# Will this change to a Trainium2 kernel pass its check?

The kernel runs 3 model parts in a row (dcn, ernie, nllbd) on the 8 cores of one Trainium2 chip. It is written with Tile and Bass and kept as a source tree under src/, which a build step joins into one file. The check builds it, runs it in the instruction-level simulator with the race detector on, and compares the outputs with a reference. The source before the change passes.

## The change

~~~diff
--- a/src/common/exchange.py
+++ b/src/common/exchange.py
@@ -8,33 +8,45 @@
 DIE = 4
 MASKS = (0x000F, 0x00F0, 0x0F00, 0xF000)
 ARMS = 256
+LATEST = 4
 class Exchange:
     def __init__(self, k, cc):
-        self.k, self.cc, self.free = k, cc, list(cc.sems)
+        self.k, self.cc, self.free, self.reading = k, cc, list(cc.sems), []
+    def _semaphores(self):
+        self.settle(LATEST)
+        return self.free.pop(0), self.free.pop(0)
+    def settle(self, keep=0):
+        while len(self.reading) > keep:
+            sem, inc, src = self.reading.pop(0)
+            self.cc.wait_inc(sem, inc, acquire_for_writing=[src], block_collective=True)
     def _send(self, dst, src, **how):
-        sem = self.free.pop(0)
-        inc = self.cc.remote_dma_broadcast_einops(dst, src, remote_sem=sem, **how)
+        sem, read = self._semaphores()
+        inc = self.cc.remote_dma_broadcast_einops(dst, src, remote_sem=sem, local_sem=read, **how)
+        self.reading.append((read, self.k.nc.gpsimd.remote_dma_broadcast_local_sem_inc, src))
         self.cc.wait_inc(sem, inc, acquire=[dst])
     def gather(self, dst, src, pattern=GATHER, **sizes):
         self._send(dst, src, repeat=pattern, **({"sizes": sizes} if sizes else {}))
     def scatter(self, dst, src, pattern=SCATTER, **sizes):
         self._send(dst, src, rearrange=pattern, **({"sizes": sizes} if sizes else {}))
-    def _to_die(self, dst, part):
-        sem = self.free.pop(0)
+    def _to_die(self, dst, part, src):
+        sem, read = self._semaphores()
         for arm in self.k.tc.SwitchCoreId([mybir.EngineType.Pool], n=ARMS):
             me, transfers = arm.logical % DIE, []
             for mate in range(DIE):
                 peer = get_cc_xor_peer_info(arm.logical, me ^ mate, node_id_4=arm.node_id_4)
                 to = bass.Dst(dst[:, me, :], rid=peer.peer_routing_id, pnc=peer.peer_pid, write_sem=sem.sem)
                 transfers.append(bass.RemoteDMATransfer(dma_engine_mask=MASKS[mate], src=part(mate), dst=to))
-            self.cc.remote_dma_fused(transfers)
-        self.cc.wait_inc(sem, 16, acquire=[dst])
+            self.cc.remote_dma_fused(transfers, local_sem=read)
+        self.reading.append((read, 16, src[:]))
+        self.cc.wait_inc(sem, 16, acquire=[dst[:]])
     def die_scatter(self, dst, src):
-        self._to_die(dst, lambda mate: src[:, mate, :])
+        self._to_die(dst, lambda mate: src[:, mate, :], src)
     def die_gather(self, dst, src):
-        self._to_die(dst, lambda mate: src)
+        self._to_die(dst, lambda mate: src[:], src)
 @contextmanager
 def opened(k, transfers, outs, dies_only=False):
-    with k.tc.collective(replica_groups=GROUP, sems=transfers, shared_outs=outs, alternate_barrier_sems=dies_only) as cc:
-        yield Exchange(k, cc)
+    with k.tc.collective(replica_groups=GROUP, sems=2 * transfers, shared_outs=outs, alternate_barrier_sems=dies_only) as cc:
+        ex = Exchange(k, cc)
+        yield ex
+        ex.settle()
 
--- a/src/dcn/cross.py
+++ b/src/dcn/cross.py
@@ -10,7 +10,7 @@
         acc = k.arena.bank("acc", [P, 512], F32)
         accumulate(k, acc[:], [(w[:, c, P * q : P * (q + 1)], x[:, c, :]) for c in range(8)])
         out = by_owner(z[:, :, P * q : P * (q + 1)])
-        k.nc.scalar.activation(out, split(acc[:]), ACT.Identity, bias=bias[:, q : q + 1])
+        mark(k, "z", k.nc.scalar.activation(out, split(acc[:]), ACT.Identity, bias=bias[:, q : q + 1]))
     ex.die_scatter(k.arena["dcn.z_all"], z)
 def begin(k):
     z, x0, x1 = k.arena["dcn.z_all"][:].rearrange("p r (q t) -> p (r q) t", q=2), k.arena["dcn.x"], k.arena["dcn.x1"]
--- a/src/dcn/plan.py
+++ b/src/dcn/plan.py
@@ -4,23 +4,23 @@
 COLUMNS = [("dcn_b_c0", 2), ("dcn_b_d1", 4), ("dcn_b_d2", 8)]
 ROWS = [[("dcn_b_c1", 0)], [("dcn_b_c2", 0)], [("dcn_b_d3", 0)], [("dcn_b_n", 0)], [("dcn_g_n", 0)]]
 LOADS = [
-    Load("dcn.w_c0", "dcn_w_c0", (P, 8, 256), "dcn.x", "dcn.deep1"),
+    Load("dcn.w_c0", "dcn_w_c0", (P, 8, 256), "start", "dcn.deep1"),
     Load("dcn.w_d1", "dcn_w_d1", (P, 8, 512), "dcn.x", "dcn.deep1", parts=2),
     Load("dcn.w_d2", "dcn_w_d2", (P, 4, 1024), "dcn.x", "dcn.deep2"),
     Load("dcn.w_c1", "dcn_w_c1", (P, 8, 1024), "dcn.x", "dcn.cross1", parts=2),
-    Load("dcn.w_c2", "dcn_w_c2", (P, 8, 1024), "dcn.x", "dcn.out", parts=2),
-    Load("dcn.w_d3", "dcn_w_d3", (P, 8, 1024), "dcn.x", "dcn.out", parts=2),
+    Load("dcn.w_c2", "dcn_w_c2", (P, 8, 1024), "dcn.deep1", "dcn.out", parts=2, after="z"),
+    Load("dcn.w_d3", "dcn_w_d3", (P, 8, 1024), "dcn.deep1", "dcn.out", parts=2),
 ]
 BUFFERS = [b for load in LOADS for b in load.buffers()] + [
     Buf("dcn.x", (P, 1024), "start", "dcn.out"),
     Buf("dcn.xT", (P, 8, P), "start", "dcn.cross1"),
-    Buf("dcn.z", (P, 4, 256), "dcn.deep1", "dcn.cross1"),
+    Buf("dcn.z", (P, 4, 256), "dcn.deep1", "dcn.out"),
     Buf("dcn.z_all", (P, 4, 256), "start", "dcn.cross1"),
     *(Buf(f"dcn.x_die{b}", (P, 1024), "start", "dcn.x") for b in range(4)),
     Buf("dcn.xT_die", (P, 8, 512), "dcn.x", "dcn.deep1"),
     Buf("dcn.h1T", (P, 4, 512), "dcn.deep1", "dcn.deep2"),
-    Buf("dcn.part0", (P, 4, 512), "dcn.deep2", "dcn.cross1"),
-    Buf("dcn.part1", (P, 4, 512), "dcn.deep2", "dcn.cross1"),
+    Buf("dcn.part0", (P, 4, 512), "dcn.deep2", "dcn.out"),
+    Buf("dcn.part1", (P, 4, 512), "dcn.deep2", "dcn.out"),
     Buf("dcn.part_all0", (P, 4, 512), "start", "dcn.out"),
     Buf("dcn.part_all1", (P, 4, 512), "start", "dcn.out"),
     Buf("dcn.h2T", (P, 8, P), "dcn.out", "dcn.out"),
--- a/src/dcn/x.py
+++ b/src/dcn/x.py
@@ -1,9 +1,10 @@
 import concourse.bass as bass
 from src.common.evac import copy
+from src.common.exchange import DIE
 from src.common.matmul import turn_chunks
 from src.common.shapes import P
 def load_die(k):
-    die = k.nc.sync.partition_id() // 4
+    die = k.nc.sync.partition_id() // DIE
     for g in range(8):
         dst = k.arena[f"dcn.x_die{g // 2}"][64 * (g % 2) : 64 * (g % 2 + 1), :]
         k.nc.sync.dma_start(out=dst, in_=k.ins["dcn_x"][bass.ds(die * 64 + P * g, 64), :])
--- a/src/ernie/plan.py
+++ b/src/ernie/plan.py
@@ -5,40 +5,41 @@
 COLUMNS = [("ernie_g_a", 8), ("ernie_g_m", 8)]
 ROWS = []
 LOADS = [
-    Load("ernie.w_q", "ernie_w_q", (P, 8, 256), "dcn.cross1", "ernie.attn2", after="c1"),
-    Load("ernie.w_k", "ernie_w_k", (P, 8, P), "dcn.cross1", "ernie.attn2", after="c1"),
-    Load("ernie.w_v", "ernie_w_v", (P, 8, P), "dcn.cross1", "ernie.attn2", after="c1"),
+    Load("ernie.w_q", "ernie_w_q", (P, 8, 256), "dcn.cross1", "ernie.ffn0", after="c1"),
+    Load("ernie.w_k", "ernie_w_k", (P, 8, P), "dcn.cross1", "ernie.ffn0", after="c1"),
+    Load("ernie.w_v", "ernie_w_v", (P, 8, P), "dcn.cross1", "ernie.ffn0", after="c1"),
     Load("ernie.w_o", "ernie_w_o", (P, 2, 1024), "dcn.cross1", "ernie.attn2", after="c1"),
     Load("ernie.w_gate", "ernie_w_gate", (P, 8, 384), "dcn.cross1", "ernie.ffn2", after="c1"),
     Load("ernie.w_up", "ernie_w_up", (P, 8, 384), "dcn.cross1", "ernie.ffn2", after="c1"),
     Load("ernie.w_down", "ernie_w_down", (P, 3, 1024), "dcn.cross1", "ernie.ffn2", after="c1"),
 ]
-WOVEN = ("nllbd.memory", "ernie.attn0", "ernie.attn1")
+LAST = "ernie.out2"
+WOVEN = ("nllbd.memory", "ernie.attn0", "ernie.ffn0")
 BUFFERS = [b for load in LOADS for b in load.buffers()] + [
     Buf("ernie.angles", (P, 2, 6, 64), "start", "dcn.deep2"),
     *(Buf(f"ernie.angles{i}", (P, 6, 64, 2), "dcn.deep2", "dcn.deep2") for i in range(2)),
-    Buf("ernie.cos", (P, TOKENS), "dcn.deep2", "ernie.attn2"),
-    Buf("ernie.sin", (P, TOKENS), "dcn.deep2", "ernie.attn2"),
+    Buf("ernie.cos", (P, TOKENS), "dcn.deep2", "ernie.ffn0"),
+    Buf("ernie.sin", (P, TOKENS), "dcn.deep2", "ernie.ffn0"),
     Buf("ernie.x", (P, 8, P), "dcn.hand", "ernie.mid2"),
     Buf("ernie.kT", (P, TOKENS), "ernie.attn0", "ernie.attn2"),
     Buf("ernie.v", (P, 6, P), "ernie.attn0", "ernie.attn2"),
 ]
 for b in range(BLOCKS):
     BUFFERS += [
-        Buf(f"ernie.raw{b}", (P, 4, 256), WOVEN[b], f"ernie.attn{b}"),
+        Buf(f"ernie.raw{b}", (P, 4, 256), WOVEN[b], WOVEN[b] if b == 2 else f"ernie.attn{b}"),
         Buf(f"ernie.q{b}", (P, 2, 256), WOVEN[b], f"ernie.attn{b}"),
         Buf(f"ernie.mix{b}", (P, 2, 256), f"ernie.attn{b}", f"ernie.attn{b}"),
         *(Buf(f"ernie.probs{b}{h}", (P, 256 * b + 256), f"ernie.attn{b}", f"ernie.attn{b}") for h in range(2)),
         *(Buf(f"ernie.probsT{b}{l}", (P, 2 * b + 2, 2, P), f"ernie.attn{b}", f"ernie.attn{b}") for l in range(2)),
-        Buf(f"ernie.in{b}", (P, 256), "dcn.hand", f"ernie.attn{b}"),
+        Buf(f"ernie.in{b}", (P, 256), "dcn.hand", "ernie.ffn0"),
         Buf(f"ernie.in_all{b}", (P, 8, 256), "dcn.hand", f"ernie.attn{b}"),
-        Buf(f"ernie.o_send{b}", (P, 8, 256), f"ernie.attn{b}", f"ernie.mid{b}"),
+        Buf(f"ernie.o_send{b}", (P, 8, 256), f"ernie.attn{b}", LAST if b else "ernie.ffn0"),
         Buf(f"ernie.o_all{b}", (P, 8, 256), "dcn.hand", f"ernie.mid{b}"),
         Buf(f"ernie.mid{b}", (P, 256), f"ernie.mid{b}", f"ernie.out{b}", F32),
-        Buf(f"ernie.h{b}", (P, 256), f"ernie.mid{b}", f"ernie.ffn{b}"),
+        Buf(f"ernie.h{b}", (P, 256), f"ernie.mid{b}", LAST),
         Buf(f"ernie.h_all{b}", (P, 8, 256), "dcn.hand", f"ernie.ffn{b}"),
-        Buf(f"ernie.d_send{b}", (P, 8, 256), f"ernie.ffn{b}", f"ernie.out{b}"),
+        Buf(f"ernie.d_send{b}", (P, 8, 256), f"ernie.ffn{b}", LAST),
         Buf(f"ernie.d_all{b}", (P, 8, 256), "dcn.hand", f"ernie.out{b}"),
-        Buf(f"ernie.y{b}", (32, 1024), f"ernie.out{b}", f"ernie.out{b}"),
+        Buf(f"ernie.y{b}", (32, 1024), f"ernie.out{b}", LAST),
     ]
 
--- a/src/schedule.py
+++ b/src/schedule.py
@@ -12,12 +12,13 @@
 from src.nllbd import memory
 ORDER = [
     ("start", "dcn.x"), ("dcn.deep1",), ("dcn.deep2",), ("dcn.cross1",), ("dcn.out",), ("dcn.hand",), ("nllbd.memory",), ("ernie.attn0",),
-    ("ernie.attn1", "ernie.mid0"), ("ernie.attn2", "ernie.ffn0", "ernie.mid1"),
-    ("ernie.out0", "ernie.ffn1", "ernie.mid2", "ernie.out1", "ernie.ffn2", "ernie.out2", "nllbd.self", "nllbd.self_out",
+    ("ernie.attn1", "ernie.mid0"), ("ernie.ffn0", "ernie.mid1"),
+    ("ernie.attn2", "ernie.out0", "ernie.ffn1", "ernie.mid2", "ernie.out1", "ernie.ffn2", "ernie.out2", "nllbd.self", "nllbd.self_out",
      "nllbd.cross", "nllbd.cross_out", "nllbd.ffn", "nllbd.out"),
 ]
 def _start(k):
     k.nc.scalar.preload_act_table_set("natural_log_exp_and_others")
+    k.stream.advance("start")
     dcn_x.load_die(k)
     k.vec.load(k.nc.scalar)
     rope.load(k)
@@ -30,6 +31,7 @@
         dcn_x.turn_die(k)
         k.vec.turn()
         cross.first(k, ex)
+        at("dcn.deep1")
         deep.first(k)
         dcn_x.turn_own(k)
         deep.second(k, ex)
@@ -51,7 +53,8 @@
     at("dcn.hand")
     with opened(k, len(_received(k)), _received(k)) as ex:
         hand.send(k, ex, ss)
-        hand.gather(k, ex, 1)
+        for j in range(3):
+            hand.gather(k, ex, j)
         at("nllbd.memory")
         run(qkv.block(k, 0))
         at("ernie.attn0")
@@ -67,19 +70,17 @@
         _second_block(k, ex, w)
         _third_block(k, ex, w)
         w.add(n=nllbd.layer(k, ex, at))
-        w.play("ama mam aqaqa oooO")
+        w.play("am am am aq aq A O")
         at("ernie.attn1")
-        w.play("qqQ bmbM b xb X bB ttT")
-        hand.gather(k, ex, 0)
-        w.play("fff r")
+        w.play("q Q b m b M x b X b B T")
+        k.late.turn()
+        hand.gather(k, ex, 3)
+        w.play("f")
         at("ernie.ffn0")
-        w.play("fffF rrrR yY")
-        k.late.turn()
+        w.play("ff r fffF rr R y Y")
         w.play("pP")
-        hand.gather(k, ex, 2)
         at("ernie.out0")
-        w.play("cc n gc n c n g n c n C n gg uu n uU gG n z n Z n vvv n s n S n vv n v V n h n H nnN")
-        hand.gather(k, ex, 3)
+        w.play("cc n g n c n n c n c n gg C n uu U g n g n n g n n G n Z n s S n vv n v n v n vv V n h H N")
         w.finish()
 def _second_block(k, ex, w):
     w.add(
~~~

## Review

Nothing has been read yet beyond the diff. The diff reorders the phases in src/schedule.py and the weave strings, so the first question is how the schedule advances phases, opens collectives and adds the woven strands, and which letter of a string runs which generator.

~~~text
$ cat -n src/schedule.py | sed -n '1,80p'
1	from src.common import consts
2	from src.common.exchange import opened
3	from src.common.fibers import Weave, run
4	from src.common.shapes import BF16
5	from src.dcn import cross, deep, hand
6	from src.dcn import out as dcn_out
7	from src.dcn import x as dcn_x
8	from src.ernie import attention, attn_out, ffn, mid, qkv, rope
9	from src.ernie import out as ernie_out
10	from src.ernie.config import BLOCKS
11	from src.nllbd import flow as nllbd
12	from src.nllbd import memory
13	ORDER = [
14	    ("start", "dcn.x"), ("dcn.deep1",), ("dcn.deep2",), ("dcn.cross1",), ("dcn.out",), ("dcn.hand",), ("nllbd.memory",), ("ernie.attn0",),
15	    ("ernie.attn1", "ernie.mid0"), ("ernie.attn2", "ernie.ffn0", "ernie.mid1"),
16	    ("ernie.out0", "ernie.ffn1", "ernie.mid2", "ernie.out1", "ernie.ffn2", "ernie.out2", "nllbd.self", "nllbd.self_out",
17	     "nllbd.cross", "nllbd.cross_out", "nllbd.ffn", "nllbd.out"),
18	]
19	def _start(k):
20	    k.nc.scalar.preload_act_table_set("natural_log_exp_and_others")
21	    dcn_x.load_die(k)
22	    k.vec.load(k.nc.scalar)
23	    rope.load(k)
24	    k.stream.advance("dcn.x")
25	    consts.build(k)
26	    dcn_x.load_own(k)
27	def _dcn(k, at):
28	    received = [k.arena[f"dcn.{n}"][:] for n in ("z_all", "part_all0", "part_all1")]
29	    with opened(k, len(received), received, dies_only=True) as ex:
30	        dcn_x.turn_die(k)
31	        k.vec.turn()
32	        cross.first(k, ex)
33	        deep.first(k)
34	        dcn_x.turn_own(k)
35	        deep.second(k, ex)
36	        rope.tables(k)
37	        cross.begin(k)
38	        dcn_out.gain(k)
39	        run(cross.second(k))
40	        at("dcn.cross1")
41	        for half in range(2):
42	            deep.reduce(k, half)
43	        return dcn_out.output(k, cross.third(k))
44	def _received(k):
45	    names = ["nllbd.x"] + [f"nllbd.{n}_all" for n in ("mix", "o", "cmix", "co", "part", "sum")]
46	    names += [f"ernie.{n}_all{b}" for n in ("in", "o", "h", "d") for b in range(BLOCKS)]
47	    return [k.arena[n][:] for n in names] + [t[:, :] for t in (*k.y0_all, *k.y1_all)]
48	def _layers(k, at, ss):
49	    k.y0_all = [k.nc.dram_tensor(f"y0_all{j}", [256, 1024], BF16) for j in range(hand.PIECES)]
50	    k.y1_all = [k.nc.dram_tensor(f"y1_all{b}", [256, 1024], BF16) for b in range(BLOCKS)]
51	    at("dcn.hand")
52	    with opened(k, len(_received(k)), _received(k)) as ex:
53	        hand.send(k, ex, ss)
54	        hand.gather(k, ex, 1)
55	        at("nllbd.memory")
56	        run(qkv.block(k, 0))
57	        at("ernie.attn0")
58	        k.late.load(k.nc.sync)
59	        w = Weave(
60	            m=memory.keys_values(k),
61	            a=attention.block(k, 0),
62	            o=attn_out.block(k, ex, 0),
63	            x=mid.block(k, ex, 0),
64	            f=ffn.block(k, ex, 0),
65	            p=ernie_out.block(k, ex, 0),
66	        )
67	        _second_block(k, ex, w)
68	        _third_block(k, ex, w)
69	        w.add(n=nllbd.layer(k, ex, at))
70	        w.play("ama mam aqaqa oooO")
71	        at("ernie.attn1")
72	        w.play("qqQ bmbM b xb X bB ttT")
73	        hand.gather(k, ex, 0)
74	        w.play("fff r")
75	        at("ernie.ffn0")
76	        w.play("fffF rrrR yY")
77	        k.late.turn()
78	        w.play("pP")
79	        hand.gather(k, ex, 2)
80	        at("ernie.out0")
~~~

The schedule shows that strings of letters drive generators and that phases advance through at and k.stream.advance, but not how either works. Following k.stream.advance, at and the after markers in the diff: where are stream, mark, advance, late and the arena defined and used?

~~~text
$ grep -rnE 'mark\(|def advance|class |def at|stream|def (opened|finish|play|bank)|k\.late|after=|ORDER' src
src/main.py:4:from src.common.stream import Stream
src/main.py:12:from src.schedule import ORDER, run_all
src/main.py:20:    last = ORDER[-1][-1]
src/main.py:28:        k = Kernel(tc, ins, outs, Arena(sbuf, psum, bufs, ORDER), work)
src/main.py:30:        k.late = Vectors(k, "late", nllbd_plan.COLUMNS, nllbd_plan.ROWS)
src/main.py:31:        k.stream = Stream(k, LOADS)
src/ernie/plan.py:3:from src.common.stream import Load
src/ernie/plan.py:8:    Load("ernie.w_q", "ernie_w_q", (P, 8, 256), "dcn.cross1", "ernie.attn2", after="c1"),
src/ernie/plan.py:9:    Load("ernie.w_k", "ernie_w_k", (P, 8, P), "dcn.cross1", "ernie.attn2", after="c1"),
src/ernie/plan.py:10:    Load("ernie.w_v", "ernie_w_v", (P, 8, P), "dcn.cross1", "ernie.attn2", after="c1"),
src/ernie/plan.py:11:    Load("ernie.w_o", "ernie_w_o", (P, 2, 1024), "dcn.cross1", "ernie.attn2", after="c1"),
src/ernie/plan.py:12:    Load("ernie.w_gate", "ernie_w_gate", (P, 8, 384), "dcn.cross1", "ernie.ffn2", after="c1"),
src/ernie/plan.py:13:    Load("ernie.w_up", "ernie_w_up", (P, 8, 384), "dcn.cross1", "ernie.ffn2", after="c1"),
src/ernie/plan.py:14:    Load("ernie.w_down", "ernie_w_down", (P, 3, 1024), "dcn.cross1", "ernie.ffn2", after="c1"),
src/ernie/ffn.py:25:    mark(k, f"ffn{b}", k.last)
src/ernie/qkv.py:17:        mark(k, f"qkv{b}", inst)
src/nllbd/norm.py:10:    gain, bias = k.late.column(f"nllbd_g_{which}"), k.late.column(f"nllbd_b_{which}")
src/nllbd/norm.py:21:    w, b = k.weight(weight), k.late.column(bias)
src/nllbd/plan.py:3:from src.common.stream import Load
src/nllbd/plan.py:14:    Load("nllbd.w_q", "nllbd_w_q", (P, 8, P), "ernie.attn0", "nllbd.self", after="qkv0"),
src/nllbd/plan.py:15:    Load("nllbd.w_k", "nllbd_w_k", (P, 8, P), "ernie.attn0", "nllbd.self", after="qkv0"),
src/nllbd/plan.py:16:    Load("nllbd.w_v", "nllbd_w_v", (P, 8, P), "ernie.attn0", "nllbd.self", after="qkv0"),
src/nllbd/plan.py:17:    Load("nllbd.w_o", "nllbd_w_o", (P, 8, P), "ernie.attn0", "nllbd.self_out", after="qkv0"),
src/nllbd/plan.py:18:    Load("nllbd.w_cq", "nllbd_w_cq", (P, 8, P), "ernie.attn0", "nllbd.cross", after="qkv0"),
src/nllbd/plan.py:19:    Load("nllbd.w_co", "nllbd_w_co", (P, 8, P), "ernie.attn0", "nllbd.cross_out", after="qkv0"),
src/nllbd/plan.py:20:    Load("nllbd.w_up", "nllbd_w_up", (P, 8, 512), "ernie.ffn0", "nllbd.ffn", after="ffn0"),
src/nllbd/plan.py:21:    Load("nllbd.w_down", "nllbd_w_down", (P, 4, 1024), "ernie.ffn0", "nllbd.ffn", after="ffn0"),
src/nllbd/self_attn.py:16:    nc.scalar.activation(kT[:], acc[:], ACT.Identity, bias=k.late.column("nllbd_b_k"))
src/nllbd/self_attn.py:18:    pairs = [(s[:, :ROWS], r) for s, r in k.late.row_term(["nllbd_b_v"], 0, P)]
src/nllbd/ffn.py:8:    wu, wd, bias = k.weight("nllbd.w_up"), k.weight("nllbd.w_down"), k.late.column("nllbd_b_up")
src/nllbd/attn_out.py:7:    pairs = [(s[:, :ROWS], r) for s, r in k.late.row_term([f"nllbd_b_{name}"], 0, P)]
src/nllbd/attend.py:6:def attend(k, out, kT, values, tile, causal):
src/nllbd/out.py:7:    pairs = [(s[:, :ROWS], r) for s, r in k.late.row_term(["nllbd_b_down"], 0, P)]
src/schedule.py:13:ORDER = [
src/schedule.py:24:    k.stream.advance("dcn.x")
src/schedule.py:58:        k.late.load(k.nc.sync)
src/schedule.py:77:        k.late.turn()
src/schedule.py:103:    at = lambda stage: k.stream.advance(stage)
src/dcn/cross.py:26:        mark(k, "c1", nc.vector.tensor_mul(t[:], acc[:], x0[:, at]))
src/dcn/plan.py:3:from src.common.stream import Load
(60 lines in all)
~~~

The grep listed the loads that carry an after marker (c1, qkv0, ffn0), which the diff extends with z; it named src/common/stream.py as the home of Stream and Load but did not show the rules. How does Stream place and gate a load?

~~~text
$ cat -n src/common/stream.py | sed -n '1,70p'
1	from dataclasses import dataclass
2	from src.common.arena import Buf
3	from src.common.order import wait_for
4	RING = 16
5	@dataclass(frozen=True)
6	class Load:
7	    name: str
8	    source: str
9	    shape: tuple
10	    at: str
11	    last: str
12	    parts: int = 1
13	    after: str = ""
14	    first: int = 0
15	    def buffers(self):
16	        p, chunks, width = self.shape
17	        return [Buf(f"{self.name}.{i}", (p, chunks // self.parts, width), self.at, self.last) for i in range(self.parts)]
18	class Weight:
19	    def __init__(self, k, load):
20	        self.tiles = [k.arena[b.name] for b in load.buffers()]
21	        self.step = load.shape[1] // load.parts
22	    def __getitem__(self, at):
23	        rows, c, columns = at
24	        return self.tiles[c // self.step][rows, c % self.step, columns]
25	class Stream:
26	    def __init__(self, k, loads):
27	        self.k, self.loads, self.count = k, {x.name: x for x in loads}, 0
28	        self.ring = [k.tc.alloc_semaphore(f"stream{i}") for i in range(RING)]
29	    def weight(self, name):
30	        return Weight(self.k, self.loads[name])
31	    def advance(self, stage):
32	        for load in self.loads.values():
33	            if load.at == stage:
34	                self._issue(load)
35	    def _issue(self, load):
36	        k = self.k
37	        src = k.ins[load.source].rearrange("(c p) n -> p c n", p=load.shape[0])
38	        step = load.shape[1] // load.parts
39	        for i, buf in enumerate(load.buffers()):
40	            dst, sem = k.arena[buf.name], self.ring[self.count % RING]
41	            self.count += 1
42	            with k.tc.tile_critical(name=f"load_{self.count}", done={(sem, 16): [dst[:]]}) as section:
43	                k.nc.sync.dma_start(out=dst[:], in_=src[:, load.first + step * i : load.first + step * (i + 1), :]).then_inc(sem, 16)
44	            if load.after:
45	                wait_for(k, section, load.after)
~~~

The schedule listing left open how k.arena, k.last, weight and mark work; src/main.py:28 builds Kernel and Arena. What do the kernel object and its helpers do?

~~~text
$ cat -n src/common/kernel.py | sed -n '1,60p'
1	SINGLE = ("stats", "moments", "keys", "values", "yT", "gate512", "exp512", "silu512", "gate256", "exp256", "silu256", "hidden0", "hidden1", "hidden2")
2	class Kernel:
3	    def __init__(self, tc, ins, outs, arena, work):
4	        self.tc, self.nc, self.ins, self.outs = tc, tc.nc, ins, outs
5	        self.arena, self.work = arena, work
6	        self.count, self.marks = 0, {}
7	    def weight(self, name):
8	        return self.stream.weight(name)
9	    def tmp(self, shape, dtype, tag):
10	        self.count += 1
11	        return self.work.tile(list(shape), dtype, tag=tag, name=f"{tag}_{self.count}", bufs=1 if tag in SINGLE else 2)
~~~

Kernel.tmp gives fourteen tags one buffer and the others two, so interleaved generators may contend, and Stream gates a load through wait_for. A changed weave meets slots, PSUM banks and placement. How does Arena place buffers?

~~~text
$ grep -rnE '^ *(def|class|return|yield|if|for|while|self|raise|with|else|assert|[a-z_, ]+ =|k\.|w\.)|next\(' src/common/arena.py
15:class Buf:
22:    def size(self):
23:        return -(-nbytes(self.shape, self.dtype) // 32) * 32
24:def _slack(placed, lo, hi, first, last):
25:    slack = 99
26:    for o, size, f, l in placed:
27:        if o < hi and lo < o + size:
28:            gap = max(first - l, f - last)
29:            if gap <= 0:
30:                return None
31:            slack = min(slack, gap)
32:    return slack
33:def _place(bufs, at, limit, rest):
34:    placed, out = [], {}
35:    for b in bufs:
36:        first, last = at[b.first], at[b.last]
37:        assert first <= last, b
38:        spots = []
39:        for o in sorted({0} | {o + size for o, size, _, _ in placed}):
40:            slack = _slack(placed, o, o + b.size, first, last)
41:            if slack is not None:
45:    return out, max(bufs, key=lambda b: out[b.name] + b.size)
46:def solve(bufs, order, limit=ARENA_BYTES, rounds=60):
47:    at = {s: i for i, stages in enumerate(order) for s in stages}
48:    for rest in RESTS:
49:        todo = sorted(bufs, key=lambda b: (-b.size, at[b.first], b.name))
50:        for _ in range(rounds):
51:            out, top = _place(todo, at, limit, rest)
52:            if out[top.name] + top.size <= limit:
53:                return out
56:    raise AssertionError(f"the arena is too small: {top.name} ends at {out[top.name] + top.size}")
57:class Arena:
58:    def __init__(self, sbuf, psum, bufs, order):
59:        self.sbuf, self.psum = sbuf, psum
60:        self.bufs = {b.name: b for b in bufs}
61:        self.offsets = solve(bufs, order)
62:        self.tiles, self.turn = {}, {}
63:    def __getitem__(self, name):
64:        if name not in self.tiles:
65:            b = self.bufs[name]
(46 lines in all)
~~~

The arena code decides which buffers share bytes, and the arena search ran over that file alone. Following the weave strings of the diff, which tags of k.tmp and which PSUM banks does each ernie strand take, in what order, and where does it yield?

~~~text
$ grep -rnE 'yield|tmp\(|bank\(|^def |softmax|ex\.' src/ernie
src/ernie/rope.py:3:def load(k):
src/ernie/rope.py:6:def tables(k):
src/ernie/rope.py:12:def turn(k, out, raw, ps, b):
src/ernie/rope.py:17:    from_raw, from_ps = k.tmp([P, n, 256], BF16, "rope_a"), k.tmp([P, n, 256], BF16, "rope_b")
src/ernie/mid.py:5:def block(k, ex, b):
src/ernie/mid.py:9:    acc = k.arena.bank("aux", [P, 8, 32], F32)
src/ernie/mid.py:12:    sq = k.tmp([P, 256], BF16, "square")
src/ernie/mid.py:15:    gained = k.tmp([P, 8, 32], F32, "normed")
src/ernie/mid.py:18:    yield
src/ernie/mid.py:19:    ss = k.arena.bank("aux", [P, 32], F32)
src/ernie/mid.py:21:    scale = k.tmp([P, 32], F32, "scale32")
src/ernie/mid.py:24:    ex.gather(k.arena[f"ernie.h_all{b}"][:], hT[:])
src/ernie/attention.py:4:from src.common.softmax import exponentials, scaled_identity
src/ernie/attention.py:6:def _scores(k, q, l, tile):
src/ernie/attention.py:8:    s = k.arena.bank("wide", [P, 1024], F32) if n > 512 else k.arena.bank("score", [P, 512], F32)
src/ernie/attention.py:15:def _turned(k, out, probs, total, tile, head):
src/ernie/attention.py:19:        ps = k.arena.bank("tp", [P, n, P], F32)
src/ernie/attention.py:23:def block(k, b):
src/ernie/attention.py:37:        acc = k.arena.bank("aux", [P, HEADS, P], F32)
src/ernie/attention.py:41:    yield
src/ernie/attention.py:43:    yield
src/ernie/attention.py:45:    yield
src/ernie/attention.py:47:    yield
src/ernie/attention.py:49:    yield
src/ernie/ffn.py:6:def _silu(k, gate):
src/ernie/ffn.py:8:    g, e, out = (k.tmp([P, n], t, name) for t, name in ((F32, f"gate{n}"), (F32, f"exp{n}"), (BF16, f"silu{n}")))
src/ernie/ffn.py:15:def block(k, ex, b):
src/ernie/ffn.py:18:    hid = [k.tmp([P, 256], BF16, f"hidden{j}") for j in range(3)]
src/ernie/ffn.py:20:        acc = k.arena.bank("dense", [P, 2, 8, 32], F32)
src/ernie/ffn.py:26:    yield
src/ernie/ffn.py:30:    yield
src/ernie/ffn.py:34:    yield
src/ernie/ffn.py:37:        acc = k.arena.bank("dense", [P, 2, 8, 32], F32)
src/ernie/ffn.py:43:            yield
src/ernie/ffn.py:44:    ex.scatter(k.arena[f"ernie.d_all{b}"][:], send[:])
src/ernie/attn_out.py:4:def block(k, ex, b):
src/ernie/attn_out.py:8:        acc = k.arena.bank("dense", [P, 2, 256], F32)
src/ernie/attn_out.py:15:            yield
src/ernie/attn_out.py:16:    ex.scatter(k.arena[f"ernie.o_all{b}"][:], send[:])
src/ernie/qkv.py:6:def block(k, b):
(53 lines in all)
~~~

The lists showed Arena refusing overlapping phase spans where buffers share bytes, attention.block(k, b) yielding five times and taking wide, score, tp and aux banks. Which tiles does attention.block hold across each yield, and what comes between?

~~~text
$ cat -n src/ernie/attention.py | sed -n '1,52p'
1	from src.common.evac import copy
2	from src.common.matmul import accumulate
3	from src.common.shapes import F32, P
4	from src.common.softmax import exponentials, scaled_identity
5	from src.ernie.config import HEADS, SCALE
6	def _scores(k, q, l, tile):
7	    n, kT = P * (tile + 1), k.arena["ernie.kT"]
8	    s = k.arena.bank("wide", [P, 1024], F32) if n > 512 else k.arena.bank("score", [P, 512], F32)
9	    for lo in range(0, n, 512):
10	        hi = min(n, lo + 512)
11	        k.nc.tensor.matmul(s[:, lo:hi], q[:, P * l : P * (l + 1)], kT[:, lo:hi], start=True, stop=hi < n)
12	        if hi == n:
13	            k.nc.tensor.matmul(s[:, n - P : n], k.arena["ident"][:], k.arena["mask"][:], start=False, stop=True)
14	    return s[:, :n]
15	def _turned(k, out, probs, total, tile, head):
16	    diag = scaled_identity(k, total, P)
17	    for r0 in range(0, tile + 1, 4):
18	        n = min(4, tile + 1 - r0)
19	        ps = k.arena.bank("tp", [P, n, P], F32)
20	        for r in range(n):
21	            accumulate(k, ps[:, r, :], [(probs[:, P * (r0 + r) : P * (r0 + r + 1)], diag[:])])
22	        copy(k, out[:, r0 : r0 + n, head, :], ps[:])
23	def block(k, b):
24	    q, v, mixT = k.arena[f"ernie.q{b}"], k.arena["ernie.v"], k.arena[f"ernie.mix{b}"]
25	    turned = [k.arena[f"ernie.probsT{b}{l}"] for l in range(2)]
26	    def start(l):
27	        out = []
28	        for head in range(HEADS):
29	            s = _scores(k, q[:, head, :], l, 2 * b + l)
30	            probs = k.arena[f"ernie.probs{b}{head}"]
31	            out.append((probs, exponentials(k, probs[:, : s.shape[1]], s, P, SCALE)))
32	        return out
33	    def turn(l, heads):
34	        for head, (probs, total) in enumerate(heads):
35	            _turned(k, turned[l], probs, total, 2 * b + l, head)
36	    def mix(l):
37	        acc = k.arena.bank("aux", [P, HEADS, P], F32)
38	        accumulate(k, acc[:], [(v[:, r, :], turned[l][:, r]) for r in range(2 * b + l + 1)])
39	        copy(k, mixT[:, :, P * l : P * (l + 1)], acc[:])
40	    first = start(0)
41	    yield
42	    turn(0, first)
43	    yield
44	    second = start(1)
45	    yield
46	    mix(0)
47	    yield
48	    turn(1, second)
49	    yield
50	    mix(1)
~~~

Lines 4 and 8 of src/ernie/attention.py named softmax and the score banks. The work tiles they take decide whether an attention strand can hold a slot that strand n needs. What do exponentials and scaled_identity allocate, and on which tags?

~~~text
$ grep -rnE 'tmp\(|^def |tile\(|bank|return|nc\.|min_|free|bufs|mark|wait|next\(|order|yield|for |while |isupper|lower' src/common/softmax.py
2:def exponentials(k, out, scores, rows, scale):
4:    shift, total = k.tmp([rows, 1], F32, "shift"), k.tmp([rows, 1], F32, "total")
5:    nc.vector.reduce_max(out=shift[:], in_=scores, axis=AXIS_X)
6:    nc.vector.tensor_scalar(out=shift[:], in0=shift[:], scalar1=-scale, scalar2=None, op0=ALU.mult)
7:    nc.scalar.activation(out, scores, ACT.Exp, bias=shift[:], scale=scale, accum_out=total[:])
8:    return total
9:def scaled_identity(k, total, rows):
10:    inverse, diag = k.tmp([rows, 1], F32, "inverse"), k.tmp([rows, rows], BF16, "diag")
11:    k.nc.vector.reciprocal(inverse[:], total[:])
12:    k.nc.vector.tensor_scalar(out=diag[:], in0=k.arena["ident"][:rows, :rows], scalar1=inverse[:], scalar2=None, op0=ALU.mult)
13:    return diag
~~~

The SINGLE list in src/common/kernel.py names keys, values and yT. Following strand n of the diff into the attention part of the nllbd layer, listed as src/nllbd/attend.py:6: what does attend take, and does it yield while holding it?

~~~text
$ cat -n src/nllbd/attend.py | sed -n '1,30p'
1	from src.common.evac import copy
2	from src.common.matmul import accumulate
3	from src.common.shapes import BF16, F32, P
4	from src.common.softmax import exponentials, scaled_identity
5	from src.nllbd.config import HEADS, ROWS, SCALE
6	def attend(k, out, kT, values, tile, causal):
7	    q, n = k.arena["nllbd.q"], kT.shape[1]
8	    tiles = len(values)
9	    probsT = k.tmp([tile, tiles, HEADS, ROWS], BF16, f"probsT{tiles}")
10	    heads = []
11	    for h in range(HEADS):
12	        s = k.arena.bank("score", [ROWS, n], F32)
13	        terms = [(q[:, h, :], kT)]
14	        if causal:
15	            terms.append((k.arena["ident"][:, :ROWS], k.arena["mask"][:, :ROWS]))
16	        accumulate(k, s[:], terms)
17	        probs = k.tmp([ROWS, n], BF16, f"probs{tiles}")
18	        heads.append((probs, exponentials(k, probs[:], s[:], ROWS, SCALE)))
19	    yield
20	    for h, (probs, total) in enumerate(heads):
21	        diag = scaled_identity(k, total, ROWS)
22	        ps = k.arena.bank("tp", [tile, tiles, ROWS], F32)
23	        for r in range(tiles):
24	            accumulate(k, ps[:, r, :], [(probs[:, tile * r : tile * (r + 1)], diag[:])])
25	        copy(k, probsT[:, :, h, :], ps[:])
26	    yield
27	    for h in range(HEADS):
28	        acc = k.arena.bank("aux", [P, ROWS], F32)
29	        accumulate(k, acc[:], [(values[r], probsT[:, r, h, :]) for r in range(tiles)])
30	        at = slice(64 * h, 64 * (h + 1))
~~~

Each exponentials call takes one total tile, a tag outside SINGLE and so two buffers; attention.block reads its two totals only in turn, after a yield (lines 40-48), and attend does the same. Weave stays unread. At which step does strand n reach attend, counting the nllbd yields?

~~~text
$ grep -rnE 'yield|attend\(|def |rows_of|total' src/nllbd
src/nllbd/cross_attn.py:5:def mix(k, ex):
src/nllbd/cross_attn.py:7:    yield from norm.turned(k, hT, k.arena["nllbd.x1"], "c")
src/nllbd/cross_attn.py:8:    yield
src/nllbd/cross_attn.py:10:    yield
src/nllbd/cross_attn.py:12:    yield from attend(k, k.arena["nllbd.cmix"], k.arena["nllbd.kcT"][:], [vc[:, r, :] for r in range(3)], P, causal=False)
src/nllbd/norm.py:5:def turned(k, hT, x, which):
src/nllbd/norm.py:9:    yield
src/nllbd/norm.py:20:def queries(k, hT, weight, bias):
src/nllbd/flow.py:2:def layer(k, ex, at):
src/nllbd/flow.py:4:    yield from self_attn.mix(k, ex)
src/nllbd/flow.py:5:    yield
src/nllbd/flow.py:7:    yield from attn_out.add(k, ex, "o", "nllbd.mix_all", "nllbd.x", "nllbd.x1")
src/nllbd/flow.py:9:    yield from cross_attn.mix(k, ex)
src/nllbd/flow.py:10:    yield
src/nllbd/flow.py:12:    yield from attn_out.add(k, ex, "co", "nllbd.cmix_all", "nllbd.x1", "nllbd.x2")
src/nllbd/flow.py:14:    yield from ffn.partial(k, ex)
src/nllbd/flow.py:15:    yield
src/nllbd/flow.py:17:    yield from out.output(k, ex)
src/nllbd/memory.py:5:def keys_values(k):
src/nllbd/memory.py:10:        yield
src/nllbd/memory.py:14:    yield
src/nllbd/self_attn.py:7:def mix(k, ex):
src/nllbd/self_attn.py:10:    yield from norm.turned(k, hT, k.arena["nllbd.x"][:ROWS, :], "a")
src/nllbd/self_attn.py:11:    yield
src/nllbd/self_attn.py:22:    yield
src/nllbd/self_attn.py:23:    yield from attend(k, k.arena["nllbd.mix"], kT[:], [v[:]], ROWS, causal=True)
src/nllbd/ffn.py:7:def partial(k, ex):
src/nllbd/ffn.py:10:    yield from norm.turned(k, hT, k.arena["nllbd.x2"], "m")
src/nllbd/ffn.py:11:    yield
src/nllbd/ffn.py:19:    yield
src/nllbd/attn_out.py:4:def add(k, ex, name, mixed, x, out):
src/nllbd/attn_out.py:11:    yield
src/nllbd/attend.py:6:def attend(k, out, kT, values, tile, causal):
src/nllbd/attend.py:19:    yield
src/nllbd/attend.py:20:    for h, (probs, total) in enumerate(heads):
src/nllbd/attend.py:21:        diag = scaled_identity(k, total, ROWS)
src/nllbd/attend.py:26:    yield
src/nllbd/out.py:4:def output(k, ex):
src/nllbd/out.py:5:    nc, parts, total = k.nc, k.arena["nllbd.part_all"], k.arena["nllbd.sum"]
src/nllbd/out.py:10:    nc.vector.tensor_copy(total[:], acc[:])
(42 lines in all)
~~~

Strand n passes yields norm.py:9, self_attn.py:11 and self_attn.py:22, so its fourth step allocates two totals and its fifth reads them. Which generators do c, g, b, t and Q name in schedule.py, and where does the changed string put the fourth and fifth n step against the third block's held totals?

~~~text
$ cat -n src/schedule.py | sed -n '80,125p'
80	        at("ernie.out0")
81	        w.play("cc n gc n c n g n c n C n gg uu n uU gG n z n Z n vvv n s n S n vv n v V n h n H nnN")
82	        hand.gather(k, ex, 3)
83	        w.finish()
84	def _second_block(k, ex, w):
85	    w.add(
86	        q=qkv.block(k, 1),
87	        b=attention.block(k, 1),
88	        t=attn_out.block(k, ex, 1),
89	        y=mid.block(k, ex, 1),
90	        g=ffn.block(k, ex, 1),
91	        s=ernie_out.block(k, ex, 1),
92	    )
93	def _third_block(k, ex, w):
94	    w.add(
95	        r=qkv.block(k, 2),
96	        c=attention.block(k, 2),
97	        u=attn_out.block(k, ex, 2),
98	        z=mid.block(k, ex, 2),
99	        v=ffn.block(k, ex, 2),
100	        h=ernie_out.block(k, ex, 2),
101	    )
102	def run_all(k):
103	    at = lambda stage: k.stream.advance(stage)
104	    with k.tc.manual_schedule():
105	        _start(k)
106	        _layers(k, at, _dcn(k, at))
~~~

How a letter steps its generator was left open by src/schedule.py:59-79, which only calls Weave from src/common/fibers.py. What do a small letter, a capital and finish do, and does a capital run its strand to the end?

~~~text
$ cat -n src/common/fibers.py | sed -n '1,50p'
1	class Weave:
2	    def __init__(self, **fibers):
3	        self.fibers, self.done = fibers, set()
4	    def add(self, **fibers):
5	        assert not self.fibers.keys() & fibers.keys()
6	        self.fibers.update(fibers)
7	    def play(self, pattern):
8	        for letter in pattern.replace(" ", ""):
9	            name = letter.lower()
10	            assert name not in self.done, f"fiber {name} is over"
11	            if letter.isupper():
12	                run(self.fibers[name])
13	                self.done.add(name)
14	            elif next(self.fibers[name], self) is self:
15	                self.done.add(name)
16	    def finish(self):
17	        for name in self.fibers.keys() - self.done:
18	            assert next(self.fibers[name], self) is self, f"fiber {name} has steps left"
19	def run(*fibers):
20	    for fiber in fibers:
21	        for _ in fiber:
22	            pass
~~~

fibers.py:7-15 showed that a small letter runs to the next yield and a capital to the end; schedule.py:96 showed that c is attention.block(k, 2). Between the third and fifth c step the old string runs only the fourth n step, of the two attend steps, while the new one runs both. Does this close a cycle of waits on the total slots?

## Verdict

1. The change gives each send a local semaphore and waits on it later for the source reads (settle), moves arena lifetimes and loads, and reweaves the strands.
2. Tag total is outside SINGLE, so kernel.py:11 gives it two buffers. c step 3 (attention.py:44) makes two totals; c step 5 (line 48) reads them through reciprocal (softmax.py:11, vector).
3. The first five n yields are norm.py:9, self_attn.py:11, self_attn.py:22, attend.py:19 and attend.py:26. So n4 makes two more totals by scalar activation (softmax.py:7), and n5 reads them with a vector reciprocal.
4. Old string: c1 c2 n1 g c3 n2 c4 n3 g n4 c5 n5. The n4 activation waits for a slot, but the c5 reciprocals stand ahead of n5 on vector, run and free both slots.
5. New string: c1 c2 n1 g n2 c3 n3 n4 c4 n5 c5. The n5 reciprocal waits for the n4 activation; that waits for the slots of c; their last readers are the c5 reciprocals, which stand behind n5 on vector. This is a cycle if engines keep program order, likely under manual_schedule (schedule.py:104), whose library code was not read.
6. Still open: local semaphore counts (16, and local_sem_inc), the number of semaphores at 2 * transfers, whether every source outlives settle, arena fit, the z marker (wait_for unread), PSUM banks, and the gather order with late.turn. None was read to its end. The cycle weighs most: deadlock.

Forecast: deadlock.

## The check

~~~text
tile_stack_dcn_ernie_nllbd.py: 45 modules, 1247 lines
E   concourse.bass_interp.DeadlockException: Deadlock detected!
E   Tile total_94_2391 (needed by I-2394, InstActivation from src/common/softmax.py:7) is waiting for a slot of tag 'total' of pool 'work' (bufs=2); all of that tag's slots are held by total_86_2337, total_88_2346.
E   If the tiles on a line above must be live at the same time, raise bufs= for their tag or give some of them another tag.
Core 0 deadlocked waiting for tile slot total_94_2391 (space=SB, bytes=4096, tag=Some("total_work_98")) in I-2394
(cores stuck: [0]; every core's waits and its program are in check.log)
1 failed
~~~

## Finding the cause

The check names total_94 from softmax.py:7 waiting while total_86 and total_88 hold both slots of the tag. What does self_attn.mix allocate and send in its third to sixth steps?

~~~text
$ cat -n src/nllbd/self_attn.py | sed -n '1,30p'
1	from src.common.evac import copy
2	from src.common.matmul import accumulate
3	from src.common.shapes import ACT, BF16, F32, P
4	from src.nllbd import norm
5	from src.nllbd.attend import attend
6	from src.nllbd.config import ROWS
7	def mix(k, ex):
8	    nc, wk, wv = k.nc, k.weight("nllbd.w_k"), k.weight("nllbd.w_v")
9	    hT = k.tmp([P, 8, ROWS], BF16, "turned")
10	    yield from norm.turned(k, hT, k.arena["nllbd.x"][:ROWS, :], "a")
11	    yield
12	    norm.queries(k, hT, "nllbd.w_q", "nllbd_b_q")
13	    acc = k.arena.bank("aux", [P, ROWS], F32)
14	    accumulate(k, acc[:], [(wk[:, c, :], hT[:, c, :]) for c in range(8)])
15	    kT = k.tmp([P, ROWS], BF16, "keys")
16	    nc.scalar.activation(kT[:], acc[:], ACT.Identity, bias=k.late.column("nllbd_b_k"))
17	    acc = k.arena.bank("aux", [ROWS, P], F32)
18	    pairs = [(s[:, :ROWS], r) for s, r in k.late.row_term(["nllbd_b_v"], 0, P)]
19	    accumulate(k, acc[:], pairs + [(hT[:, c, :], wv[:, c, :]) for c in range(8)])
20	    v = k.tmp([ROWS, P], BF16, "values")
21	    copy(k, v[:], acc[:])
22	    yield
23	    yield from attend(k, k.arena["nllbd.mix"], kT[:], [v[:]], ROWS, causal=True)
24	    ex.gather(k.arena["nllbd.mix_all"][:], k.arena["nllbd.mix"][:])
~~~

The same message leaves open what else stood blocked beside I-2394. The whole log carries the waits of the core. Which instructions does check.log list as waiting, and from which source lines?

~~~text
$ grep -rnE 'softmax.py|total_8[68]|total_94|waiting|blocked' check.log
2:Core 0, ins I-2403, InstActivation from src/common/softmax.py:7 deadlocked waiting for instruction I-2394, InstActivation from src/common/softmax.py:7 to start in instruction I-2403
3:Core 0, ins I-2410, InstTensorCopy from src/common/evac.py:6 deadlocked waiting for instruction I-2403, InstActivation from src/common/softmax.py:7 to start in instruction I-2410
4:Core 0, ins I-2413, InstReciprocal from src/common/softmax.py:11 deadlocked waiting for instruction I-2394, InstActivation from src/common/softmax.py:7 to complete in instruction I-2413
5:Core 0, ins I-2414, InstTensorScalarPtr from src/common/softmax.py:12 deadlocked waiting for instruction I-2413, InstReciprocal from src/common/softmax.py:11 to complete in instruction I-2414
6:Core 0, ins I-2416, InstMatmult from src/common/matmul.py:5 deadlocked waiting for instruction I-2414, InstTensorScalarPtr from src/common/softmax.py:12 to complete in instruction I-2416
7:Core 0, ins I-2416, InstMatmult from src/common/matmul.py:5 deadlocked waiting for instruction I-2394, InstActivation from src/common/softmax.py:7 to complete in instruction I-2416
8:Core 0, ins I-2417, InstTensorCopy from src/common/evac.py:4 deadlocked waiting for instruction I-2416, InstMatmult from src/common/matmul.py:5 to complete in instruction I-2417
9:Core 0, ins I-2417, InstTensorCopy from src/common/evac.py:4 deadlocked waiting for instruction I-2414, InstTensorScalarPtr from src/common/softmax.py:12 to start in instruction I-2417
10:Core 0, ins I-2420, InstReciprocal from src/common/softmax.py:11 deadlocked waiting for instruction I-2403, InstActivation from src/common/softmax.py:7 to complete in instruction I-2420
11:Core 0, ins I-2420, InstReciprocal from src/common/softmax.py:11 deadlocked waiting for instruction I-2413, InstReciprocal from src/common/softmax.py:11 to start in instruction I-2420
12:Core 0, ins I-2420, InstReciprocal from src/common/softmax.py:11 deadlocked waiting for instruction I-2417, InstTensorCopy from src/common/evac.py:4 to start in instruction I-2420
13:Core 0, ins I-2421, InstTensorScalarPtr from src/common/softmax.py:12 deadlocked waiting for instruction I-2420, InstReciprocal from src/common/softmax.py:11 to complete in instruction I-2421
14:Core 0, ins I-2421, InstTensorScalarPtr from src/common/softmax.py:12 deadlocked waiting for instruction I-2414, InstTensorScalarPtr from src/common/softmax.py:12 to start in instruction I-2421
15:Core 0, ins I-2423, InstMatmult from src/common/matmul.py:5 deadlocked waiting for instruction I-2421, InstTensorScalarPtr from src/common/softmax.py:12 to complete in instruction I-2423
16:Core 0, ins I-2423, InstMatmult from src/common/matmul.py:5 deadlocked waiting for instruction I-2403, InstActivation from src/common/softmax.py:7 to complete in instruction I-2423
17:Core 0, ins I-2423, InstMatmult from src/common/matmul.py:5 deadlocked waiting for instruction I-2416, InstMatmult from src/common/matmul.py:5 to start in instruction I-2423
[cut]
~~~

Lines 12 to 23 of self_attn.py put n step 3 before attend, and check.log showed reciprocal I-2413 waiting for blocked activation I-2394, with reciprocal I-2420 waiting behind it. The question for this run is whether taking the fifth c step before the fifth n step clears the cycle, and what the check finds behind it.

The message names total_94, needed by exponentials (softmax.py:7) in strand n, with both slots of tag total held by total_86 and total_88. Those two come from the third c step, start(1) at attention.py:44, and are read by turn(1) at attention.py:48 in the fifth. The changed string in src/schedule.py plays c3 n3 n4 c4 n5 c5. Step n4 asks for the slots; step n5 puts its reciprocal I-2413 on vector, waiting for activation I-2394 of n4; reciprocal I-2420, and likely those of c5, start after I-2413. So the readers that would free total_86 and total_88 stand behind an instruction waiting for their slots. The old string played c5 between n4 and n5. The changed weave line of schedule.py set it off.

~~~diff
--- a/src/schedule.py
+++ b/src/schedule.py
@@ -80,7 +80,7 @@
         w.play("ff r fffF rr R y Y")
         w.play("pP")
         at("ernie.out0")
-        w.play("cc n g n c n n c n c n gg C n uu U g n g n n g n n G n Z n s S n vv n v n v n vv V n h H N")
+        w.play("cc n g n c n c n c n n gg C n uu U g n g n n g n n G n Z n s S n vv n v n v n vv V n h H N")
         w.finish()
 def _second_block(k, ex, w):
     w.add(
~~~

The order becomes c3 n3 c4 n4 c5 n5, so the reciprocals of c5 precede those of n5 on vector and free both total slots. The deadlock on tag total should vanish and the kernel likely passes, though the settle counts and source lifetimes were not read to their end.

~~~text
tile_stack_dcn_ernie_nllbd.py: 45 modules, 1247 lines
Relative error of output 0 in the simulator: 3.261e-03
Relative error of output 1 in the simulator: 4.745e-03
Relative error of output 2 in the simulator: 5.923e-03
1 passed
~~~

## Why

The changed weave string in src/schedule.py plays c3 n3 n4 c4 n5 c5. Step c3 fills both slots of tag total, and c5 reads those tiles. The activation I-2394 of n4 needs a slot. Reciprocal I-2413 of n5 waits for I-2394, and the reciprocals of c5 are written after it on vector. Inside manual_schedule without engines=, each engine issues in written order (docs, 02-tile.md). The build stopped with total_94 waiting on total_86 and total_88. The order c3 n3 c4 n4 c5 n5 passed; that patch swapped n4 with c4 as well as n5 with c5, so the runs do not isolate the second swap.

With both total slots filled by c3 before n4 asked for them, the weave held where c5 came before n5, in the source before the change and in the patched version, and failed where n5 came before c5.

Read before the verdict: src/schedule.py:1-80, src/common/stream.py:1-70, src/common/kernel.py:1-60, src/ernie/attention.py:1-52, src/nllbd/attend.py:1-30, src/schedule.py:80-125, src/common/fibers.py:1-50.
